# Will this change to a Trainium2 kernel pass its check?

The kernel runs 3 model parts in a row (lintf, moonenc, read2) on the 8 cores of one Trainium2 chip. It is written with Tile and Bass and kept as a source tree under src/, which a build step joins into one file. The check builds it, runs it in the instruction-level simulator with the race detector on, and compares the outputs with a reference. The source before the change passes.

## The change

~~~diff
--- a/src/common/arena.py
+++ b/src/common/arena.py
@@ -5,7 +5,7 @@
     for name, size in sizes:
         ZONES[name] = (at, size)
         at += size
-_lay([("const", 4608), ("turnw", 37440), ("table", 55296), ("read", 13120),
+_lay([("const", 6656), ("turnw", 37440), ("table", 55296), ("read", 13120),
       ("wo", 16384), ("mlp", 16384), ("qkv", 8192), ("x", 12288), ("norm", 12288), ("hid", 6144), ("keep", 28256)])
 END = max(a + n for a, n in ZONES.values())
 class Zone:
--- a/src/common/consts.py
+++ b/src/common/consts.py
@@ -9,7 +9,7 @@
         self.pick = z.put("pick", [P, 176], BF)
         self.ones = z.put("ones", [P, P], BF)
         self.half = z.put("half", [P, 1], F32)
-        self.raw = z.put("raw", [P, 64], BF)
+        self.vec = z.put("vec", [P, 1024], BF)
         self.cols = z.put("cols", [P, 64], F32)
         self.bv = z.put("bv", [P, P], BF)
         self.rows = z.put("rows", [P, 1024], BF)
--- /dev/null
+++ b/src/common/vectors.py
@@ -0,0 +1,13 @@
+from src.common.names import AF
+def turn(pe, c, psum, at, n, width, blocks):
+    src = c.vec[at : at + n, :width].rearrange("v (p j) -> v j p", j=blocks)
+    step = n + n % 2
+    for j in range(blocks):
+        out = psum[: width // blocks, j * step : j * step + n]
+        last = pe.transpose(out, src[:, j, :], c.ident[at : at + n, at : at + n])
+    return last
+def out(act, cols, psum, n, blocks):
+    step = n + n % 2
+    src = psum[:, : blocks * step].rearrange("p (j v) -> p j v", v=step)[:, :, :n]
+    return act.activation(cols.rearrange("p (j v) -> p j v", v=n), src, AF.Copy)
+
--- a/src/lintf/config.py
+++ b/src/lintf/config.py
@@ -6,8 +6,8 @@
 NEXT, LATE_N = 416, 304
 LATE = ((5, "act"), (7, "act"), (6, "act"), (5, "act"), (7, "dve"), (6, "act"), (5, "dve"), (7, "act"), (6, "dve"), (5, "act"), (7, "dve"), (5, "act"))
 LATE_WINDOWS = (range(0, 4), range(4, 12))
-G_A, B_A, B_QK, G_M, B_M, B_UP = 0, 8, 16, 18, 26, 34
-EARLY = 18
-NEG_B, B_ONE = 54, 56
-ROW_O, ROW_D = 0, 32
+G_A, B_A, G_M, B_M = ([4 * j + v for j in range(8)] for v in range(4))
+B_UP = 48
+VEC, VEC_UP = 0, 64
+ROW_O, ROW_D, ROW_QK = 0, 32, 96
 
--- a/src/lintf/loads.py
+++ b/src/lintf/loads.py
@@ -1,8 +1,9 @@
 import concourse.bass as bass
 from src.common.names import P
 from src.lintf import config as C
-def _col(c, ins, name, at, n):
-    return c.raw[:, at : at + n], ins[name].rearrange("(p j) -> p j", p=P)
+def _row(tile, partition, vector, at=0):
+    n = vector.shape[-1]
+    return tile[partition : partition + 1, at : at + n], vector[None, :]
 def own(L, ins, pid):
     rows = ins["x"].rearrange("(i s r) c -> s i r c", s=8, r=16)[bass.ds(pid, 1)]
     return {"l.xo": (L.xo[:], rows.rearrange("s i r c -> (s i) r c"))}
@@ -13,22 +14,18 @@
     out = {f"l.x{i}": (L.x[:, i, :], x[i * P : (i + 1) * P, :]) for i in range(C.TILES)}
     for n, w in (("q", L.wq), ("k", L.wk), ("v", L.wv)):
         out["l.w" + n] = w[:], ins["w_" + n].rearrange(by_dim, j=8)
-    out |= {
-        "l.g_a": _col(c, ins, "g_a", C.G_A, 8),
-        "l.b_a": _col(c, ins, "b_a", C.B_A, 8),
-        "l.b_q": _col(c, ins, "b_q", C.B_QK, 1),
-        "l.b_k": _col(c, ins, "b_k", C.B_QK + 1, 1),
+    for n, name in enumerate(("g_a", "b_a", "g_m", "b_m")):
+        out["l." + name] = _row(c.vec, C.VEC + n, ins[name])
+    return out | {
+        "l.b_q": _row(c.rows, C.ROW_QK, ins["b_q"]),
+        "l.b_k": _row(c.rows, C.ROW_QK, ins["b_k"], P),
         "l.b_v": (c.bv[:], ins["b_v"][:].partition_broadcast(P)),
-    }
-    return out | {
-        "l.b_o": (c.rows[C.ROW_O : C.ROW_O + 1, :], ins["b_o"][None, :]),
+        "l.b_o": _row(c.rows, C.ROW_O, ins["b_o"]),
         "l.wo0": (L.wo[:, :4, :], wo[:, :4, :]),
         "l.wo1": (L.wo[:, 4:, :], wo[:, 4:, :]),
-        "l.g_m": _col(c, ins, "g_m", C.G_M, 8),
-        "l.b_m": _col(c, ins, "b_m", C.B_M, 8),
-        "l.b_mup": _col(c, ins, "b_mup", C.B_UP, 4),
+        "l.b_mup": _row(c.vec, C.VEC_UP, ins["b_mup"]),
         "l.wu": (L.wu[:], ins["w_mup"].rearrange(by_dim, j=8)),
         "l.wd": (L.wd[:], ins["w_mdown"].rearrange(by_dim, j=4)),
-        "l.b_mdown": (c.rows[C.ROW_D : C.ROW_D + 1, :], ins["b_mdown"][None, :]),
+        "l.b_mdown": _row(c.rows, C.ROW_D, ins["b_mdown"]),
     }
 
--- a/src/lintf/merge.py
+++ b/src/lintf/merge.py
@@ -1,13 +1,9 @@
-from src.common import banks, exchange, mm, norm
+from src.common import banks, exchange, mm, norm, vectors
 from src.common.names import AF, OP
 from src.common.stream import RING
 from src.lintf import config as C
+from src.moonenc import config as MC
 from src.order import N
-def vectors(K):
-    pool, c, M = K.pool, K.c, K.lm
-    for n in ("g_m", "b_m", "b_mup"):
-        pool.wait_ge(K.ring[N["l." + n] % RING], 16 * (N["l." + n] // RING + 1))
-    pool.tensor_copy(c.cols[:, C.G_M : C.B_UP + 4], c.raw[:, C.G_M : C.B_UP + 4]).then_inc(M.po3, 1)
 def residual(K):
     pe, L, c = K.pe, K.l, K.c
     pe.wait_ge(K.lm.ac2, 7)
@@ -17,6 +13,16 @@
         at = slice(512 * n, 512 * n + 512)
         pairs = [(c.ident[:96, :96], L.xo[:, at]), (c.ones[0:1, :96], c.rows[C.ROW_O : C.ROW_O + 1, at])]
         mm.chain(pe, banks.bank(K.pairs, n)[:96, :], pairs, stop=False)
+def columns(K):
+    pe, act, c = K.pe, K.act, K.c
+    for n in ("l.b_mup", "m.g_a0", "m.g_m0", "m.g_a1", "m.g_m1"):
+        pe.wait_ge(K.ring[N[n] % RING], 16 * (N[n] // RING + 1))
+    up, gains = banks.half(K.pairs, 6)[:, :8], banks.half(K.pairs, 6)[: MC.KP, 16:32]
+    vectors.turn(pe, c, up, C.VEC_UP, 1, 512, 4)
+    vectors.turn(pe, c, gains, MC.VEC, 4, MC.D, MC.KB).then_inc(K.vec, 1)
+    act.wait_ge(K.vec, 3)
+    vectors.out(act, c.cols[:, C.B_UP : C.B_UP + 4], up, 1, 4).then_inc(K.vec, 1)
+    vectors.out(act, c.cols[: MC.KP, MC.GAIN : MC.GAIN + 16], gains, 4, MC.KB).then_inc(K.vec, 1)
 def sums(K):
     pe, L, M = K.pe, K.l, K.lm
     pe.wait_ge(M.land_mix, 16)
@@ -39,7 +45,7 @@
     dve.tensor_scalar(mv[:, 1:2], mv[:, 1:2], C.EPS, None, OP.add).then_inc(M.dv3, 1)
     pool.wait_ge(M.dv3, 3)
     norm.inverse(pool, rstd, mv[:, 1:2], K.c.half[:96]).then_inc(M.po3, 1)
-    dve.wait_ge(M.po3, 2)
+    dve.wait_ge(M.po3, 1)
     norm.minus(dve, nmr, mv[:, 0:1], rstd).then_inc(M.dv3, 1)
     norm.center(dve, L.xh2[:, :512], half[0], mv[:, 0:1], rstd).then_inc(M.dv3, 1)
     act.wait_ge(M.dv3, 4)
@@ -56,7 +62,7 @@
     act.wait_ge(M.pe3, 4)
     for j in range(8):
         src = banks.half(K.pairs, 2 + j // 5)[:, (j % 5) * 96 : (j % 5 + 1) * 96].rearrange("p (i r) -> p i r", r=16)
-        gain, bias = c[:, C.G_M + j : C.G_M + j + 1], c[:, C.B_M + j : C.B_M + j + 1]
+        gain, bias = c[:, C.G_M[j] : C.G_M[j] + 1], c[:, C.B_M[j] : C.B_M[j] + 1]
         if j < 5:
             dve.tensor_scalar(L.h2[:, :, j, :], src, gain, bias, OP.mult, OP.add).then_inc(M.dv3, 1)
         else:
--- a/src/lintf/mlp.py
+++ b/src/lintf/mlp.py
@@ -20,6 +20,7 @@
             out = acc[:, k * n * P : (k + 1) * n * P].rearrange("p (i s r) -> p i s r", i=n, r=16)
             last = mm.chain(pe, out, [(L.wu[:, j, :].rearrange("p (c m) -> p m c", m=4)[:, m, :], rows[:, j]) for j in range(8)])
         last.then_inc(M.up, 1)
+        act.wait_ge(K.vec, 5)
         act.wait_ge(M.up, g + 1)
         for k in range(2):
             m = 2 * (g % 2) + k
--- a/src/lintf/norm1.py
+++ b/src/lintf/norm1.py
@@ -1,17 +1,16 @@
-from src.common import banks, mm, norm
+from src.common import banks, mm, norm, vectors
 from src.common.names import AF, OP
 from src.common.stream import RING
 from src.lintf import config as C
 from src.order import N
-def vectors(K):
-    pool, c, M = K.pool, K.c, K.lm
-    for n in ("g_a", "b_a", "b_q", "b_k"):
-        pool.wait_ge(K.ring[N["l." + n] % RING], 16 * (N["l." + n] // RING + 1))
-    pool.tensor_copy(c.cols[:, : C.EARLY], c.raw[:, : C.EARLY]).then_inc(M.po1, 1)
-    pool.wait_ge(M.po1, 4)
-    b = c.cols[:, C.B_QK : C.B_QK + 2]
-    pool.tensor_scalar(c.cols[:, C.NEG_B : C.NEG_B + 2], b, -1.0, None, OP.mult).then_inc(M.po1, 1)
-    pool.tensor_scalar(c.cols[:, C.B_ONE : C.B_ONE + 2], b, 1.0, None, OP.add).then_inc(M.po1, 1)
+def columns(K):
+    pe, act, c = K.pe, K.act, K.c
+    for n in ("g_a", "b_a", "g_m", "b_m"):
+        pe.wait_ge(K.ring[N["l." + n] % RING], 16 * (N["l." + n] // RING + 1))
+    psum = banks.half(K.pairs, 3)
+    vectors.turn(pe, c, psum, C.VEC, 4, C.D, 8).then_inc(K.vec, 1)
+    act.wait_ge(K.vec, 1)
+    vectors.out(act, c.cols[:, :32], psum, 4, 8).then_inc(K.vec, 1)
 def stats(K, i):
     dve, L, M, n = K.dve, K.l, K.lm, N[f"l.x{i}"]
     dve.wait_ge(K.ring[n % RING], 16 * (n // RING + 1))
@@ -27,11 +26,9 @@
         dve.tensor_scalar(var, var, C.EPS, None, OP.add).then_inc(M.dv1, 1)
         pool.wait_ge(M.dv1, 4 * i + 3)
         norm.inverse(pool, rstd, var, K.c.half[:]).then_inc(M.po1, 1)
-        if i == 2:
-            vectors(K)
         if i < 5:
             stats(K, i + 1)
-        dve.wait_ge(M.po1, i + 1 if i < 3 else i + 4)
+        dve.wait_ge(M.po1, i + 1)
         if i < 3:
             norm.minus(dve, L.nmr[:, i : i + 1], mean, rstd).then_inc(M.dv1, 1)
             act.wait_ge(M.dv1, 4 * i + 5)
@@ -56,16 +53,17 @@
 def block(K, g, j):
     c = K.c.cols
     src = banks.half(K.pairs, j // 2)[:, (j % 2) * C.HALF : (j % 2 + 1) * C.HALF]
-    return K.l.hT[:, j, g * C.HALF : (g + 1) * C.HALF], src, c[:, C.G_A + j : C.G_A + j + 1], c[:, C.B_A + j : C.B_A + j + 1]
+    return K.l.hT[:, j, g * C.HALF : (g + 1) * C.HALF], src, c[:, C.G_A[j] : C.G_A[j] + 1], c[:, C.B_A[j] : C.B_A[j] + 1]
 def out_act(K, g, blocks):
     act, M = K.act, K.lm
-    act.wait_ge(M.po1, 4)
+    act.wait_ge(K.vec, 2)
     act.wait_ge(M.pe1, 3 if g == 0 else 9)
     for j in blocks:
         dst, src, gain, bias = block(K, g, j)
         act.activation(dst, src, AF.Identity, scale=gain, bias=bias).then_inc(M.ac1, 1)
 def out_dve(K, g, blocks):
     dve, M = K.dve, K.lm
+    dve.wait_ge(K.vec, 2)
     dve.wait_ge(M.pe1, 9)
     for j in blocks:
         dst, src, gain, bias = block(K, g, j)
--- a/src/lintf/program.py
+++ b/src/lintf/program.py
@@ -17,6 +17,7 @@
     def spin(bank, count):
         warm.spin(K.pe, K.c.ident, banks.bank(K.pairs, bank), count)
     start(K)
+    norm1.columns(K)
     spin(4, 10)
     norm1.rows(K)
     for i in range(3):
@@ -32,7 +33,6 @@
     project.sums(K, 1)
     project.elu_act(K, 1)
     project.elu_dve(K, 1)
-    merge.vectors(K)
     tables(K)
     mix.scores(K, lambda count: spin(6, count))
     mix.masked(K)
@@ -41,6 +41,7 @@
     mix.divided(K)
     mix.turned(K, lambda count: spin(5, count))
     merge.residual(K)
+    merge.columns(K)
     spin(5, 12)
     merge.sums(K)
     spin(5, 10)
--- a/src/lintf/project.py
+++ b/src/lintf/project.py
@@ -15,19 +15,24 @@
     pe, L, M = K.pe, K.l, K.lm
     q, k, v = (banks.bank(K.pairs, b)[:, : C.HALF] for b in BANKS[g])
     at = slice(g * C.HALF, (g + 1) * C.HALF)
+    row = slice(C.ROW_QK, C.ROW_QK + 1)
+    ones = K.c.ones[row, :].unsqueeze(1).to_broadcast([1, 3, P])
     if g == 0:
-        for n in ("wq", "wk", "wv"):
+        for n in ("b_q", "b_k", "wq", "wk", "wv"):
             pe.wait_ge(K.ring[N["l." + n] % RING], 16 * (N["l." + n] // RING + 1))
     steps = [(j, s) for j in range(C.KB) for s in "qkv"] if g == 0 else [(j, s) for s in "qkv" for j in range(C.KB)]
     for j, s in steps:
         start, stop = j == 0, j == C.KB - 1
         if g == 1 and start and s != "q":
             pe.wait_ge(M.dv1, 29 if s == "k" else 30)
+        if start and s != "v":
+            out, at_row = (q, 0) if s == "q" else (k, P)
+            pe.matmul(out.rearrange("p (i t) -> p i t", i=3), K.c.rows[row, at_row : at_row + P], ones, start=True, stop=False)
         if s == "q":
             wait_block(K, g, j)
-            last = pe.matmul(q, L.wq[:, j, :], L.hT[:, j, at], start=start, stop=stop)
+            last = pe.matmul(q, L.wq[:, j, :], L.hT[:, j, at], start=False, stop=stop)
         elif s == "k":
-            last = pe.matmul(k, L.wk[:, j, :], L.hT[:, j, at], start=start, stop=stop)
+            last = pe.matmul(k, L.wk[:, j, :], L.hT[:, j, at], start=False, stop=stop)
         else:
             for i in range(3):
                 tok = slice(g * C.HALF + i * P, g * C.HALF + (i + 1) * P)
@@ -35,14 +40,13 @@
         if stop:
             last.then_inc(M.pe1, 1)
 def elu_act(K, g):
-    act, L, M, c = K.act, K.l, K.lm, K.c.cols
-    act.wait_ge(M.po1, 6)
+    act, L, M = K.act, K.l, K.lm
     for n in range(2):
         act.wait_ge(M.pe1, 4 + n if g == 0 else 10 + n)
         if g == 1:
             act.wait_ge(M.dv1, 29 + n)
         src = banks.bank(K.pairs, BANKS[g][n])[:, : C.HALF]
-        act.activation(L.e[:, n, :], src, AF.Relu, scale=-1.0, bias=c[:, C.NEG_B + n : C.NEG_B + n + 1]).then_inc(M.ac1, 1)
+        act.activation(L.e[:, n, :], src, AF.Relu, scale=-1.0).then_inc(M.ac1, 1)
     for n in range(2):
         act.wait_ge(M.ac1, 12 + 8 * g + n)
         act.activation(L.e[:, n, :], L.e[:, n, :], AF.Exp, scale=-1.0).then_inc(M.ac1, 1)
@@ -52,7 +56,7 @@
     for n, out in enumerate((L.qT, L.kT)):
         dve.wait_ge(M.ac1, 14 + 8 * g + n)
         src = banks.bank(K.pairs, BANKS[g][n])[:, : C.HALF]
-        dve.scalar_tensor_tensor(out[:, at], src, c.cols[:, C.B_ONE + n : C.B_ONE + n + 1], L.e[:, n, :], OP.add, OP.max).then_inc(M.dv1, 1)
+        dve.scalar_tensor_tensor(out[:, at], src, 1.0, L.e[:, n, :], OP.add, OP.max).then_inc(M.dv1, 1)
     dve.wait_ge(M.pe1, 6 if g == 0 else 12)
     if g == 0:
         dve.wait_ge(K.ring[N["l.b_v"] % RING], 16 * (N["l.b_v"] // RING + 1))
--- a/src/moonenc/config.py
+++ b/src/moonenc/config.py
@@ -4,7 +4,7 @@
 SCALE = 0.138675049
 UP = (5, 5, 3)
 ON_ACT = (1, 4)
-GAIN = 38
+GAIN, VEC = 32, 32
 ROW = 64
 PE_A, AC_A, DV_A, PO_A = 5, 5, 12, 1
 PE_B, AC_B, DV_B = 3, 1, 4
--- a/src/moonenc/loads.py
+++ b/src/moonenc/loads.py
@@ -7,13 +7,12 @@
         out["m." + name] = c.turn_raw[:, n, :], rows.rearrange("s i r c -> (s i) r c")
     return out
 def loads(M, c, ins):
-    def gain(name, l, at):
-        return c.raw[: C.KP, at : at + 4], ins[name][l].rearrange("(p b) -> p b", b=4)
     by_dim = "(p b) c -> p b c"
     out = {"m.b_dn": (c.rows[C.ROW : C.ROW + 1, : 2 * C.D], ins["b_down"][:, :].rearrange("l c -> (l c)")[None, :])}
     for l in range(2):
-        for n, at in (("g_a", 0), ("g_m", 4)):
-            out[f"m.{n}{l}"] = gain(n, l, C.GAIN + 8 * l + at)
+        for k, n in enumerate(("g_a", "g_m")):
+            row = C.VEC + 2 * l + k
+            out[f"m.{n}{l}"] = c.vec[row : row + 1, : C.D], ins[n][l : l + 1, :]
         for n in "qkvo":
             out[f"m.w{n}{l}"] = M.w[n][:], ins["w_" + n][l].rearrange(by_dim, b=4)
         out[f"m.up{l}"] = M.up[: C.KP], ins["w_up"][l].rearrange(by_dim, b=4)
--- a/src/moonenc/mlp.py
+++ b/src/moonenc/mlp.py
@@ -26,7 +26,7 @@
     dve.wait_ge(T.dvC, dv0 + 2)
     meanwhile()
     normed.rows(K, M.x[:], T.dvC, T.poC, l * C.PO_C, dv0 + 2)
-    normed.turned(K, M.hM, C.GAIN + 8 * l + 4, 1, T.peC, T.acC, T.dvC, pe0 + 2, l * C.AC_C, dv0 + 2)
+    normed.turned(K, M.hM, C.GAIN + 2 * l + 1, 1, T.peC, T.acC, T.dvC, pe0 + 2, l * C.AC_C, dv0 + 2)
 def hidden(K, l):
     pe, act, M, T = K.pe, K.act, K.m, K.mm
     wait_load(K, f"up{l}")
--- a/src/moonenc/normed.py
+++ b/src/moonenc/normed.py
@@ -27,7 +27,8 @@
         engine.wait_ge(pe, pe0 + n + 1)
         for b in range(2):
             src, dst = bank[: C.KP, b * C.OWN : (b + 1) * C.OWN], out[: C.KP, 2 * n + b, :]
-            g = K.c.cols[: C.KP, gain + 2 * n + b : gain + 2 * n + b + 1]
+            at = gain + 4 * (2 * n + b)
+            g = K.c.cols[: C.KP, at : at + 1]
             if n == 0:
                 K.dve.tensor_scalar(dst, src, g, None, OP.mult).then_inc(mark, 1)
             else:
--- a/src/moonenc/program.py
+++ b/src/moonenc/program.py
@@ -8,7 +8,7 @@
 def prepare(K):
     K.pool.memset(K.m.hM[96:, 3, :], 1.0).then_inc(K.mm.vec, 1)
     for n, t in enumerate((K.m.qT, K.m.kT)):
-        K.pool.wait_ge(K.mm.vec, 4 + n)
+        K.pool.wait_ge(K.mm.vec, 3 + n)
         K.pool.memset(t[:], 0.0).then_inc(K.mm.vec, 1)
 def run(K):
     M, T = K.m, K.mm
@@ -17,7 +17,7 @@
     K.pool.wait_ge(K.lm.sent, 16 * 9)
     K.pool.sem_inc(T.vec, 1)
     for e in (K.pe, K.act, K.dve):
-        e.wait_ge(T.vec, 7)
+        e.wait_ge(T.vec, 6)
     fill.wait_all(K, K.pe, WINDOWS[0].stop)
     for l in range(2):
         K.dve.wait_ge(K.lm.y if l == 0 else T.dvC, 1 if l == 0 else C.DV_C)
@@ -27,7 +27,7 @@
         else:
             fill.window(K, WINDOWS[3])
             spin(4, 5)
-        normed.turned(K, M.hT, C.GAIN + 8 * l, 0, T.peA, T.acA, T.dvA, l * C.PE_A, l * C.AC_A, l * C.DV_A)
+        normed.turned(K, M.hT, C.GAIN + 2 * l, 0, T.peA, T.acA, T.dvA, l * C.PE_A, l * C.AC_A, l * C.DV_A)
         spin(4, 2)
         project.sums(K, l)
         project.turn_by_position(K, l)
--- a/src/moonenc/project.py
+++ b/src/moonenc/project.py
@@ -5,9 +5,8 @@
 from src.order import N
 def tables(K):
     pool, c, M = K.pool, K.c, K.mm
-    for n in ("g_a0", "g_m0", "g_a1", "g_m1", "cos", "sin"):
+    for n in ("cos", "sin"):
         pool.wait_ge(K.ring[N["m." + n] % RING], 16 * (N["m." + n] // RING + 1))
-    pool.tensor_copy(c.cols[: C.KP, C.GAIN : C.GAIN + 16], c.raw[: C.KP, C.GAIN : C.GAIN + 16]).then_inc(M.vec, 1)
     pool.tensor_scalar(c.turn[:, 0], c.turn_raw[:], C.SCALE, None, OP.mult).then_inc(M.vec, 1)
     pool.tensor_copy(c.turn[:, 1], c.turn_raw[:]).then_inc(M.vec, 1)
 def sums(K, l):
@@ -31,7 +30,7 @@
     src = qk[:, :, :, :32].rearrange("p t h (m two) -> p two t h m", two=2)
     dst = M.qkv[:, :, 0:2, :32].rearrange("p h t (m two) -> p two t h m", two=2)
     cos, sin = (K.c.turn[:, :, n, :].unsqueeze(2).to_broadcast([C.OWN, 2, 8, 16]) for n in range(2))
-    dve.wait_ge(T.vec, 3)
+    dve.wait_ge(T.vec, 2)
     dve.wait_ge(T.acA, ac0 + 4)
     for n, (part, table) in enumerate(((0, cos), (1, sin), (1, cos), (0, sin))):
         dve.tensor_tensor(M.tmp[:, n], src[:, part], table, OP.mult).then_inc(T.dvA, 1)
--- a/src/order.py
+++ b/src/order.py
@@ -1,7 +1,7 @@
-EARLY = ("l.g_a", "l.b_a", "l.b_q", "l.b_k")
+EARLY = ("l.g_a", "l.b_a", "l.g_m", "l.b_m")
 FIRST = (
-    "l.x0", "l.x1", "l.x2", "l.x3", "l.x4", "l.x5", "l.wq", "l.wk", "l.wv", "l.b_v",
-    "l.b_o", "l.wo0", "l.wo1", "l.g_m", "l.b_m", "l.b_mup", "l.wu", "l.wd", "l.b_mdown",
+    "l.x0", "l.x1", "l.x2", "l.x3", "l.x4", "l.x5", "l.b_q", "l.b_k", "l.wq", "l.wk", "l.wv", "l.b_v",
+    "l.b_o", "l.wo0", "l.wo1", "l.b_mup", "l.wu", "l.wd", "l.b_mdown",
     "m.g_a0", "m.g_m0", "m.g_a1", "m.g_m1", "m.b_dn",
 )
 OWN = ("l.xo", "m.cos", "m.sin")
--- a/src/schedule.py
+++ b/src/schedule.py
@@ -21,7 +21,7 @@
     nc = tc.nc
     K = SimpleNamespace(tc=tc, nc=nc, pe=nc.tensor, act=nc.scalar, dve=nc.vector, pool=nc.gpsimd, sp=nc.sync)
     K.pairs, K.ring, K.c = banks.place(nc), stream.ring(tc), Consts(nc)
-    K.made, K.end, K.end2, K.gone, K.gone2 = (tc.alloc_semaphore(n) for n in ("made", "end", "end2", "gone", "gone2"))
+    K.made, K.vec, K.end, K.end2, K.gone, K.gone2 = (tc.alloc_semaphore(n) for n in ("made", "vec", "end", "end2", "gone", "gone2"))
     K.l, K.lm = LintfPlan(nc), LintfMarks(tc)
     K.m, K.mm = MoonencPlan(nc, K.l.y), MoonencMarks(tc)
     K.r, K.rm = Read2Plan(nc, K.m.y), Read2Marks(tc)
~~~

## Review

The change loads the lintf and moonenc gains and several lintf biases as rows and turns most of these rows on the tensor engine. Which bytes do const's tiles take?

~~~text
$ cat -n src/common/consts.py | sed -n '1,31p'
1	from concourse.masks import make_identity
2	from src.common.arena import Zone
3	from src.common.names import AX, BF, F32, OP, P, ROWS
4	class Consts:
5	    def __init__(self, nc):
6	        z = Zone(nc, "const", "c")
7	        self.ident = z.put("ident", [P, P], BF)
8	        self.mask = z.put("mask", [P, P], BF)
9	        self.pick = z.put("pick", [P, 176], BF)
10	        self.ones = z.put("ones", [P, P], BF)
11	        self.half = z.put("half", [P, 1], F32)
12	        self.raw = z.put("raw", [P, 64], BF)
13	        self.cols = z.put("cols", [P, 64], F32)
14	        self.bv = z.put("bv", [P, P], BF)
15	        self.rows = z.put("rows", [P, 1024], BF)
16	        self.turn_raw = z.put("turn_raw", [96, 2, 16], BF)
17	        self.turn = z.put("turn", [96, 2, 2, 16], F32)
18	    def make(self, pool, made):
19	        pool.memset(self.ones[:], 1.0)
20	        pool.memset(self.half[:], -0.5).then_inc(made, 1)
21	        pool.memset(self.ident[:], 0.0).then_inc(made, 1)
22	        pool.wait_ge(made, 2)
23	        pool.affine_select(out=self.ident[:], in_=self.ident[:], compare_op=OP.not_equal, fill=1.0, base=0, pattern=[[-1, P]], channel_multiplier=1).then_inc(made, 1)
24	        pool.memset(self.mask[:], 1.0).then_inc(made, 1)
25	        pool.wait_ge(made, 4)
26	        pool.affine_select(out=self.mask[:], in_=self.mask[:], compare_op=OP.is_ge, fill=0.0, base=0, pattern=[[1, P]], channel_multiplier=-1).then_inc(made, 1)
27	        pool.memset(self.pick[:], 0.0).then_inc(made, 1)
28	    def picker(self, nc, made):
29	        nc.vector.wait_ge(made, 6)
30	        with nc.allow_low_precision("a sum of zeros and a single one is exact"):
31	            nc.vector.tensor_reduce(self.pick[:, 80 : 80 + ROWS], self.ident[:].rearrange("p (s r) -> p r s", r=ROWS), AX.X, OP.add).then_inc(made, 1)
~~~

How does Zone.put place a tile, and does the zone check the tiles' sum?

~~~text
$ cat -n src/common/arena.py | sed -n '8,24p'
8	_lay([("const", 4608), ("turnw", 37440), ("table", 55296), ("read", 13120),
9	      ("wo", 16384), ("mlp", 16384), ("qkv", 8192), ("x", 12288), ("norm", 12288), ("hid", 6144), ("keep", 28256)])
10	END = max(a + n for a, n in ZONES.values())
11	class Zone:
12	    def __init__(self, nc, zone, layer, span=None):
13	        self.nc, self.layer, (self.start, self.size) = nc, layer, ZONES[zone]
14	        self.size = span or self.size
15	        self.at = 0
16	    def put(self, name, shape, dtype, at=None):
17	        at = self.at if at is None else at
18	        n = 1
19	        for d in shape[1:]:
20	            n *= d
21	        n *= 4 if "32" in str(dtype) else 2
22	        assert at % 32 == 0 and at + n <= self.size, (name, at, n, self.size)
23	        self.at = at + (n + 31) // 32 * 32
24	        return self.nc.alloc_sbuf_tensor_at(f"{self.layer}_{name}", list(shape), dtype, offset=self.start + at)
~~~

Const's tiles end at 6080 bytes with vec of 2048 (256, 256, 352, 256, 32, 2048, 256, 256, 2048, 64, 256), below 6656. In src/lintf/norm1.py, which PSUM halves take the turned blocks, and which waits hold them?

~~~text
$ cat -n src/lintf/norm1.py | sed -n '1,72p'
1	from src.common import banks, mm, norm
2	from src.common.names import AF, OP
3	from src.common.stream import RING
4	from src.lintf import config as C
5	from src.order import N
6	def vectors(K):
7	    pool, c, M = K.pool, K.c, K.lm
8	    for n in ("g_a", "b_a", "b_q", "b_k"):
9	        pool.wait_ge(K.ring[N["l." + n] % RING], 16 * (N["l." + n] // RING + 1))
10	    pool.tensor_copy(c.cols[:, : C.EARLY], c.raw[:, : C.EARLY]).then_inc(M.po1, 1)
11	    pool.wait_ge(M.po1, 4)
12	    b = c.cols[:, C.B_QK : C.B_QK + 2]
13	    pool.tensor_scalar(c.cols[:, C.NEG_B : C.NEG_B + 2], b, -1.0, None, OP.mult).then_inc(M.po1, 1)
14	    pool.tensor_scalar(c.cols[:, C.B_ONE : C.B_ONE + 2], b, 1.0, None, OP.add).then_inc(M.po1, 1)
15	def stats(K, i):
16	    dve, L, M, n = K.dve, K.l, K.lm, N[f"l.x{i}"]
17	    dve.wait_ge(K.ring[n % RING], 16 * (n // RING + 1))
18	    norm.moments(dve, L.st[:, i % 2], L.x[:, i, :], C.D).then_inc(M.dv1, 1)
19	def rows(K):
20	    dve, pool, act, L, M = K.dve, K.pool, K.act, K.l, K.lm
21	    stats(K, 0)
22	    for i in range(C.TILES):
23	        mv, mean, var, rstd = L.mv[:, i], L.mv[:, i, 0:1], L.mv[:, i, 1:2], L.rstd[:, i : i + 1]
24	        dve.wait_ge(M.dv1, max(4 * i, 1))
25	        dve.bn_aggr(mv, L.st[:, i % 2]).then_inc(M.dv1, 1)
26	        dve.wait_ge(M.dv1, 4 * i + 2)
27	        dve.tensor_scalar(var, var, C.EPS, None, OP.add).then_inc(M.dv1, 1)
28	        pool.wait_ge(M.dv1, 4 * i + 3)
29	        norm.inverse(pool, rstd, var, K.c.half[:]).then_inc(M.po1, 1)
30	        if i == 2:
31	            vectors(K)
32	        if i < 5:
33	            stats(K, i + 1)
34	        dve.wait_ge(M.po1, i + 1 if i < 3 else i + 4)
35	        if i < 3:
36	            norm.minus(dve, L.nmr[:, i : i + 1], mean, rstd).then_inc(M.dv1, 1)
37	            act.wait_ge(M.dv1, 4 * i + 5)
38	            norm.center_act(act, L.xh[:, i, :], L.x[:, i, :], L.nmr[:, i : i + 1], rstd).then_inc(M.ac1, 1)
39	        else:
40	            dve.wait_ge(M.pe1, i - 2)
41	            norm.center(dve, L.xh[:, i % 3, :], L.x[:, i, :], mean, rstd).then_inc(M.dv1, 1)
42	def turns(K, tiles):
43	    pe, L, M = K.pe, K.l, K.lm
44	    for i in tiles:
45	        if i < 3:
46	            pe.wait_ge(M.ac1, i + 1)
47	        else:
48	            pe.wait_ge(M.dv1, min(4 * i + 5, 24))
49	        x = L.xh[:, i % 3, :].rearrange("p (c j) -> p j c", j=8)
50	        for b in range(4):
51	            if i == 3:
52	                pe.wait_ge(M.ac1, 2 * b + 5)
53	            out = banks.half(K.pairs, b)[:, :768].rearrange("p (j i c) -> p j i c", j=2, i=3)
54	            last = mm.turn(pe, K.c.ident, [(out[:, j, i % 3, :], x[:, 2 * b + j, :]) for j in range(2)])
55	        last.then_inc(M.pe1, 1)
56	def block(K, g, j):
57	    c = K.c.cols
58	    src = banks.half(K.pairs, j // 2)[:, (j % 2) * C.HALF : (j % 2 + 1) * C.HALF]
59	    return K.l.hT[:, j, g * C.HALF : (g + 1) * C.HALF], src, c[:, C.G_A + j : C.G_A + j + 1], c[:, C.B_A + j : C.B_A + j + 1]
60	def out_act(K, g, blocks):
61	    act, M = K.act, K.lm
62	    act.wait_ge(M.po1, 4)
63	    act.wait_ge(M.pe1, 3 if g == 0 else 9)
64	    for j in blocks:
65	        dst, src, gain, bias = block(K, g, j)
66	        act.activation(dst, src, AF.Identity, scale=gain, bias=bias).then_inc(M.ac1, 1)
67	def out_dve(K, g, blocks):
68	    dve, M = K.dve, K.lm
69	    dve.wait_ge(M.pe1, 9)
70	    for j in blocks:
71	        dst, src, gain, bias = block(K, g, j)
72	        dve.tensor_scalar(dst, src, gain, bias, OP.mult, OP.add).then_inc(M.dv1, 1)
~~~

In norm1, turns waits for M.ac1 i+1 for tiles 0 to 2 and for M.dv1 from tile 3 on. In src/lintf/project.py, which banks take q, k and v, and which waits hold the first product in each?

~~~text
$ cat -n src/lintf/project.py | sed -n '1,63p'
1	from src.common import banks
2	from src.common.names import AF, OP, P
3	from src.common.stream import RING
4	from src.lintf import config as C
5	from src.order import N
6	BANKS = ((4, 5, 6), (7, 4, 5))
7	def wait_block(K, g, j):
8	    if g == 0:
9	        K.pe.wait_ge(K.lm.ac1, 4 + j)
10	    elif j < 4:
11	        K.pe.wait_ge(K.lm.ac1, 16 + j)
12	    else:
13	        K.pe.wait_ge(K.lm.dv1, 21 + j)
14	def sums(K, g):
15	    pe, L, M = K.pe, K.l, K.lm
16	    q, k, v = (banks.bank(K.pairs, b)[:, : C.HALF] for b in BANKS[g])
17	    at = slice(g * C.HALF, (g + 1) * C.HALF)
18	    if g == 0:
19	        for n in ("wq", "wk", "wv"):
20	            pe.wait_ge(K.ring[N["l." + n] % RING], 16 * (N["l." + n] // RING + 1))
21	    steps = [(j, s) for j in range(C.KB) for s in "qkv"] if g == 0 else [(j, s) for s in "qkv" for j in range(C.KB)]
22	    for j, s in steps:
23	        start, stop = j == 0, j == C.KB - 1
24	        if g == 1 and start and s != "q":
25	            pe.wait_ge(M.dv1, 29 if s == "k" else 30)
26	        if s == "q":
27	            wait_block(K, g, j)
28	            last = pe.matmul(q, L.wq[:, j, :], L.hT[:, j, at], start=start, stop=stop)
29	        elif s == "k":
30	            last = pe.matmul(k, L.wk[:, j, :], L.hT[:, j, at], start=start, stop=stop)
31	        else:
32	            for i in range(3):
33	                tok = slice(g * C.HALF + i * P, g * C.HALF + (i + 1) * P)
34	                last = pe.matmul(v[:, i * P : (i + 1) * P], L.hT[:, j, tok], L.wv[:, j, :], start=start and i == 0, stop=stop, skip_group_check=True)
35	        if stop:
36	            last.then_inc(M.pe1, 1)
37	def elu_act(K, g):
38	    act, L, M, c = K.act, K.l, K.lm, K.c.cols
39	    act.wait_ge(M.po1, 6)
40	    for n in range(2):
41	        act.wait_ge(M.pe1, 4 + n if g == 0 else 10 + n)
42	        if g == 1:
43	            act.wait_ge(M.dv1, 29 + n)
44	        src = banks.bank(K.pairs, BANKS[g][n])[:, : C.HALF]
45	        act.activation(L.e[:, n, :], src, AF.Relu, scale=-1.0, bias=c[:, C.NEG_B + n : C.NEG_B + n + 1]).then_inc(M.ac1, 1)
46	    for n in range(2):
47	        act.wait_ge(M.ac1, 12 + 8 * g + n)
48	        act.activation(L.e[:, n, :], L.e[:, n, :], AF.Exp, scale=-1.0).then_inc(M.ac1, 1)
49	def elu_dve(K, g):
50	    dve, L, M, c = K.dve, K.l, K.lm, K.c
51	    at = slice(g * C.HALF, (g + 1) * C.HALF)
52	    for n, out in enumerate((L.qT, L.kT)):
53	        dve.wait_ge(M.ac1, 14 + 8 * g + n)
54	        src = banks.bank(K.pairs, BANKS[g][n])[:, : C.HALF]
55	        dve.scalar_tensor_tensor(out[:, at], src, c.cols[:, C.B_ONE + n : C.B_ONE + n + 1], L.e[:, n, :], OP.add, OP.max).then_inc(M.dv1, 1)
56	    dve.wait_ge(M.pe1, 6 if g == 0 else 12)
57	    if g == 0:
58	        dve.wait_ge(K.ring[N["l.b_v"] % RING], 16 * (N["l.b_v"] // RING + 1))
59	    src = banks.bank(K.pairs, BANKS[g][2])[:, : C.HALF].rearrange("p (i h e) -> p i h e", i=3, h=2)
60	    for h in range(2):
61	        bias = c.bv[:, 64 * h : 64 * h + 64].unsqueeze(1).to_broadcast([P, 3, 64])
62	        last = dve.tensor_tensor(L.va[:, 3 * g : 3 * g + 3, h, 0:64], src[:, :, h, :], bias, OP.add)
63	    last.then_inc(M.dv1, 1)
~~~

q, k and v take banks 4, 5, 6 then 7, 4, 5. In src/common/banks.py, which bytes does half give, and does half(pairs, 3) share a bank with bank 3?

~~~text
$ cat -n src/common/banks.py | sed -n '1,7p'
1	from src.common.names import BF, F32, P
2	def place(nc):
3	    return [nc.alloc_psum_tensor(f"pair{k}", [P, 2, 512], F32) for k in range(4)]
4	def bank(pairs, k):
5	    return pairs[k // 2][:, k % 2, :]
6	def half(pairs, k):
7	    return pairs[k // 2][:, k % 2, :].bitcast(BF)
~~~

Bank k is a 2048-byte half of pair k//2. In src/lintf/merge.py, which waits and banks surround the new columns call between residual and sums?

~~~text
$ cat -n src/lintf/merge.py | sed -n '1,74p'
1	from src.common import banks, exchange, mm, norm
2	from src.common.names import AF, OP
3	from src.common.stream import RING
4	from src.lintf import config as C
5	from src.order import N
6	def vectors(K):
7	    pool, c, M = K.pool, K.c, K.lm
8	    for n in ("g_m", "b_m", "b_mup"):
9	        pool.wait_ge(K.ring[N["l." + n] % RING], 16 * (N["l." + n] // RING + 1))
10	    pool.tensor_copy(c.cols[:, C.G_M : C.B_UP + 4], c.raw[:, C.G_M : C.B_UP + 4]).then_inc(M.po3, 1)
11	def residual(K):
12	    pe, L, c = K.pe, K.l, K.c
13	    pe.wait_ge(K.lm.ac2, 7)
14	    for n in ("xo", "b_o"):
15	        pe.wait_ge(K.ring[N["l." + n] % RING], 16 * (N["l." + n] // RING + 1))
16	    for n in range(2):
17	        at = slice(512 * n, 512 * n + 512)
18	        pairs = [(c.ident[:96, :96], L.xo[:, at]), (c.ones[0:1, :96], c.rows[C.ROW_O : C.ROW_O + 1, at])]
19	        mm.chain(pe, banks.bank(K.pairs, n)[:96, :], pairs, stop=False)
20	def sums(K):
21	    pe, L, M = K.pe, K.l, K.lm
22	    pe.wait_ge(M.land_mix, 16)
23	    for n in ("wo0", "wo1"):
24	        pe.wait_ge(K.ring[N["l." + n] % RING], 16 * (N["l." + n] // RING + 1))
25	    for n in range(2):
26	        at = slice(512 * n, 512 * n + 512)
27	        mm.chain(pe, banks.bank(K.pairs, n)[:96, :], [(L.mixA[:, r, :], L.wo[:, r, at]) for r in range(8)], start=False).then_inc(M.pe3, 1)
28	def normed(K):
29	    dve, act, pool, L, M = K.dve, K.act, K.pool, K.l, K.lm
30	    half = [banks.bank(K.pairs, n)[:96, :] for n in range(2)]
31	    st, mv, rstd, nmr = L.st[:96, 0], L.mv[:96, 0], L.rstd[:96, 0:1], L.nmr[:96, 0:1]
32	    for n in range(2):
33	        dve.wait_ge(M.pe3, 1 + n)
34	        last = norm.moments(dve, st[:, n : n + 1], half[n], 512)
35	    last.then_inc(M.dv3, 1)
36	    dve.wait_ge(M.dv3, 1)
37	    dve.bn_aggr(mv, st).then_inc(M.dv3, 1)
38	    dve.wait_ge(M.dv3, 2)
39	    dve.tensor_scalar(mv[:, 1:2], mv[:, 1:2], C.EPS, None, OP.add).then_inc(M.dv3, 1)
40	    pool.wait_ge(M.dv3, 3)
41	    norm.inverse(pool, rstd, mv[:, 1:2], K.c.half[:96]).then_inc(M.po3, 1)
42	    dve.wait_ge(M.po3, 2)
43	    norm.minus(dve, nmr, mv[:, 0:1], rstd).then_inc(M.dv3, 1)
44	    norm.center(dve, L.xh2[:, :512], half[0], mv[:, 0:1], rstd).then_inc(M.dv3, 1)
45	    act.wait_ge(M.dv3, 4)
46	    norm.center_act(act, L.xh2[:, 512:], half[1], nmr, rstd).then_inc(M.ac3, 1)
47	def turned(K):
48	    pe, act, dve, L, M, c = K.pe, K.act, K.dve, K.l, K.lm, K.c.cols
49	    pe.wait_ge(M.dv3, 5)
50	    pe.wait_ge(M.ac3, 1)
51	    x = L.xh2[:].rearrange("p (c j) -> p j c", j=8)
52	    for n, blocks in enumerate((range(5), range(5, 8))):
53	        out = banks.half(K.pairs, 2 + n)
54	        mm.turn(pe, K.c.ident, [(out[:, (j % 5) * 96 : (j % 5 + 1) * 96], x[:, j, :]) for j in blocks]).then_inc(M.pe3, 1)
55	    dve.wait_ge(M.pe3, 3)
56	    act.wait_ge(M.pe3, 4)
57	    for j in range(8):
58	        src = banks.half(K.pairs, 2 + j // 5)[:, (j % 5) * 96 : (j % 5 + 1) * 96].rearrange("p (i r) -> p i r", r=16)
59	        gain, bias = c[:, C.G_M + j : C.G_M + j + 1], c[:, C.B_M + j : C.B_M + j + 1]
60	        if j < 5:
61	            dve.tensor_scalar(L.h2[:, :, j, :], src, gain, bias, OP.mult, OP.add).then_inc(M.dv3, 1)
62	        else:
63	            act.activation(L.h2[:, :, j, :], src, AF.Identity, scale=gain, bias=bias).then_inc(M.ac3, 1)
64	    act.wait_ge(M.dv3, 5)
65	    for n in range(2):
66	        act.activation(L.x2[:, 512 * n : 512 * n + 512], banks.bank(K.pairs, n)[:96, :], AF.Copy).then_inc(M.ac3, 1)
67	def spread(K):
68	    pool, L, M = K.pool, K.l, K.lm
69	    pool.wait_ge(M.dv3, 10)
70	    pool.wait_ge(M.ac3, 4)
71	    for p, (i, n) in enumerate(C.PIECES):
72	        dst = L.h2A[:, p].rearrange("p s i j r -> p s (i j r)")
73	        src = L.h2[:, i : i + n].rearrange("p i j r -> p (i j r)")
74	        exchange.gather(pool, dst, src, getattr(M, f"land_h{p}"), M.sent, "R p f -> S p R f")
~~~

residual waits for M.ac2 7. In src/lintf/mix.py, who reads and writes bank 6 before merge.columns, and what does M.ac2 7 mean?

~~~text
$ cat -n src/lintf/mix.py | sed -n '1,80p'
1	from src.common import banks, exchange, mm
2	from src.common.names import AF, OP, P
3	from src.lintf import config as C
4	def scores(K, spin):
5	    pe, L, M = K.pe, K.l, K.lm
6	    pe.wait_ge(M.dv1, 33)
7	    for b, tiles in ((0, range(4)), (2, range(4, 6))):
8	        for i in tiles:
9	            tok = slice(i * P, (i + 1) * P)
10	            at = (i - tiles[0]) * P
11	            for h in range(2):
12	                rows = slice(64 * h, 64 * h + 64)
13	                out = banks.bank(K.pairs, b + h)[:, at : at + P]
14	                m = pe.matmul(out, L.kT[rows, tok], L.qT[rows, tok], start=True, stop=True, skip_group_check=True)
15	                if i == tiles[-1]:
16	                    m.then_inc(M.pe2, 1)
17	    out = banks.half(K.pairs, 4)
18	    mm.turn(pe, K.c.ident, [(out[:, c * P : (c + 1) * P], L.kT[:, c * P : (c + 1) * P]) for c in range(5)]).then_inc(M.pe2, 1)
19	    spin(3)
20	def masked(K):
21	    dve, L, M = K.dve, K.l, K.lm
22	    for n, (h, first, tiles) in enumerate(((0, 0, 4), (1, 0, 4), (0, 4, 2), (1, 4, 2))):
23	        dve.wait_ge(M.pe2, n + 1)
24	        src = banks.bank(K.pairs, n)[:, : tiles * P].rearrange("p (i t) -> p i t", t=P)
25	        mask = K.c.mask[:].unsqueeze(1).to_broadcast([P, tiles, P])
26	        dve.tensor_tensor(L.A[:, h, first : first + tiles, :], src, mask, OP.mult).then_inc(M.dv2, 1)
27	def states(K):
28	    pe, act, L, M = K.pe, K.act, K.l, K.lm
29	    act.wait_ge(M.pe2, 5)
30	    act.activation(L.ktok[:].rearrange("p c e -> p (c e)"), banks.half(K.pairs, 4)[:, : 5 * P], AF.Copy).then_inc(M.ac2, 1)
31	    pe.wait_ge(M.ac2, 1)
32	    pe.wait_ge(M.dv1, 34)
33	    for n, (bank, slots) in enumerate(((5, range(3)), (6, range(3, 5)))):
34	        for s in slots:
35	            out = banks.bank(K.pairs, bank)[:, (s - slots[0]) * 130 : (s - slots[0] + 1) * 130]
36	            last = mm.chain(pe, out, [(L.ktok[:, c, :], L.va[:, c].rearrange("p h e -> p (h e)")) for c in range(s + 1)])
37	        last.then_inc(M.pe2, 1)
38	        act.wait_ge(M.pe2, 6 + n)
39	        src = banks.bank(K.pairs, bank)[:, : len(slots) * 130].rearrange("p (s e) -> p s e", e=130)
40	        for h in range(2):
41	            rows, cols = slice(64 * h, 64 * h + 64), slice(65 * h, 65 * h + 65)
42	            act.activation(L.state[rows, slots[0] : slots[-1] + 1, cols], src[rows, :, cols], AF.Copy).then_inc(M.ac2, 1)
43	def outputs(K, spin):
44	    pe, L, M = K.pe, K.l, K.lm
45	    for g in range(2):
46	        pe.wait_ge(M.dv2, 2 + 2 * g)
47	        for i in range(3 * g, 3 * g + 3):
48	            tok = slice(i * P, (i + 1) * P)
49	            out = banks.bank(K.pairs, 7 if g == 0 else 4)[:, (i % 3) * 130 : (i % 3 + 1) * 130]
50	            if i in (1, 4):
51	                pe.wait_ge(M.ac2, 3 if i == 1 else 5)
52	            for h in range(2):
53	                last = mm.chain(pe, out[:, 65 * h : 65 * h + 65], [(L.A[:, h, i, :], L.va[:, i, h, :])], start=h == 0, stop=i == 0)
54	            if i:
55	                last = mm.chain(pe, out, [(L.qT[:, tok], L.state[:, i - 1, :])], start=False)
56	        last.then_inc(M.pe2, 1)
57	    spin(2)
58	def divided(K):
59	    dve, L, M = K.dve, K.l, K.lm
60	    for g in range(2):
61	        dve.wait_ge(M.pe2, 8 + g)
62	        tiles = slice(3 * g, 3 * g + 3)
63	        out = banks.bank(K.pairs, 7 if g == 0 else 4)[:, :390].rearrange("p (i h e) -> p i h e", i=3, h=2)
64	        den = L.den[:, tiles, :]
65	        dve.tensor_scalar(den, out[:, :, :, 64], 1e-6, None, OP.add).then_inc(M.dv2, 1)
66	        dve.wait_ge(M.dv2, 5 + 3 * g)
67	        dve.reciprocal(den, den).then_inc(M.dv2, 1)
68	        dve.wait_ge(M.dv2, 6 + 3 * g)
69	        mix = L.mix[:, tiles, :].rearrange("p i (h e) -> p i h e", h=2)
70	        dve.tensor_tensor(mix, out[:, :, :, 0:64], den.unsqueeze(3).to_broadcast([P, 3, 2, 64]), OP.mult).then_inc(M.dv2, 1)
71	def turned(K, spin):
72	    pe, act, pool, L, M = K.pe, K.act, K.pool, K.l, K.lm
73	    for g in range(2):
74	        pe.wait_ge(M.dv2, 7 + 3 * g)
75	        out = banks.half(K.pairs, g)
76	        mm.turn(pe, K.c.ident, [(out[:, n * P : (n + 1) * P], L.mix[:, 3 * g + n, :]) for n in range(3)]).then_inc(M.pe2, 1)
77	        spin(2)
78	        act.wait_ge(M.pe2, 10 + g)
79	        dst = L.mixT[:, :, 3 * g : 3 * g + 3, :].rearrange("p s i r -> p i s r")
80	        act.activation(dst, out[:, : 3 * P].rearrange("p (i s r) -> p i s r", i=3, r=16), AF.Copy).then_inc(M.ac2, 1)
~~~

M.ac2 7 is past act's state copies, and scores waits for dv1 33, past the first half's read of v in bank 6 (dv1 31); the second half's read of v, in bank 5, raises 34. In docs, where do the pages state a rule for the first partition of an operand and for the size of SBUF?

~~~text
$ grep -rnE '[Bb]ase partition|[Ss]tart(ing)? partition|quadrant|[Ss]tart at partition|partition 96|multiple of 32|0, 32|192 ?KiB|224 ?KiB|229376|24 MiB' docs
(library or docs, not printed)
~~~

The docs give 229376 bytes of SBUF per partition, and 01-tensor-engine.md lines 431 to 433 say operands at 0, 32, 64 or 96 pick the row tile and that row tiles sharing a bank can collide. In lib/concourse, where do the simulator, race detector or matmul builder check row tiles that write one PSUM bank?

~~~text
$ grep -rnE '[Rr]ow.?tile|row_group|bank collision|collision|1004' lib/concourse
(library or docs, not printed)
~~~

race_detector.pyi line 47 names matmuls from different row tiles. When does the detector report two row tiles in one bank?

~~~text
$ cat -n lib/concourse/race_detector.pyi | sed -n '1,80p'
(library or docs, not printed)
~~~

race_detector.pyi lines 45 to 49 give, as a second case of PsumBankConflict, writes to a single bank by matmuls of two row tiles. merge.columns turns rows 64 and then 32 into bank 6. What else do the docs say of row tiles?

~~~text
$ grep -rnE '[Rr]ow[ -]til|PsumBankConflict|tile_position' docs
(library or docs, not printed)
~~~

02-tile.md line 171 counts matmuls of different row tiles into the same bank among the things Tile does not order, and asks the kernel for a wait or a drain. Does the tiling page state which row tile an operand takes?

~~~text
$ cat -n docs/trainium-docs/engines/01-tensor-engine.md | sed -n '385,440p'
(library or docs, not printed)
~~~

01-tensor-engine.md lines 431 to 439 show the row tile follows the operand's first partition, and that a transpose is a matmul. merge.columns turns rows 64 and then rows 32 to 35 into bank 6 with no wait between the two. Does the check report that pair as a bank conflict?

## Verdict

1. The change loads the lintf and moonenc gains and b_a, b_m and b_mup as rows and turns them on PE; b_q and b_k become rows that a matmul adds. merge.columns turns c.vec row 64 (b_mup) and then rows 32 to 35 (moonenc gains) into half(6), which banks.py makes bank 6.
2. Before, Pool copied raw into cols, so these vectors needed no PSUM.
3. Space: const ends at 6080 of 6656 bytes, and the arena likely ends at 228960, below the documented 229376.
4. Bank 3: turned tile 0 waits for M.ac1 1, which act raises after vectors.out. Bank 6: residual waits for M.ac2 7, past act's state copies. scores waits for dv1 33, past the read of v in bank 6 (dv1 31).
5. Counts: K.vec goes 1 PE, 2 act, 3 PE, 4 and 5 act. The po1, po3 and moonenc vec waits fall with the removed increments.
6. Values: columns 4j+v match the rows. The bias product precedes each q and k sum with start=True. dv1 29 still guards bank 4.
7. Weightiest: the first partition picks the row tile (01-tensor-engine.md line 431), so the turns use row tiles 64 and 32. Both write bank 6, back to back, and the lone increment follows the second. 02-tile.md line 171 leaves their order to the kernel, and race_detector.pyi lines 45 to 49 names this PsumBankConflict, a RaceCondition. It likely fires.
8. Still open: the wait chain from act to DVE for the moonenc gains was not read whole.

Forecast: data race.

## The check

~~~text
tile_stack_lintf_moonenc_read2.py: 41 modules, 1643 lines
E   concourse.bass_interp.WorkerRaceCondition: Worker process crashed during simulation: 1 (exit code 1), 2 (exit code 1), 3 (exit code 1), 4 (exit code 1), 5 (exit code 1), 6 (exit code 1), 7 (exit code 1), 8 (exit code 1)
E   Worker 1 raised bass_rust.PsumBankConflict: PSUM bank conflict (core 0): PE WRITE(pair3) and the earlier PE WRITE(pair3) both use PSUM bank 6, partitions 0-31, and nothing orders them: the earlier instruction is PE instruction #233 and engine PE is only synchronized with PE instructions through #223. PSUM collision: two Tensor Engine matmuls from different row tiles (stationary operands at SBUF partitions 64 and 32, tiling mode 32x128) write the same PSUM bank quadrant (partitions 0-127 and 0-103) without ordering. The PE array runs different row tiles of one tiling mode concurrently; on trn2 this is NRT error 1004 (PSUM_COLLISION) at 4 or more fp32 columns per matmul and silently wrong sums at 1-2 columns. Order the two with a semaphore wait, or put them on different banks. (neuron-cc's scheduler fences such pairs, in a pass concourse does not run; Tile serializes the accesses to each PSUM bank.)
E   Prior Instruction I-793 :  PE Matmult out=[dt.bfloat16@pair3_set+6:[[2048, 128], [1, 1]]] in=[dt.bfloat16@timed_kernel/c_ident_94_set+8256:[[128, 1], [1, 1]], dt.bfloat16@timed_kernel/c_vec_99_set+65539:[[1024, 1], [4, 128]]] start_tensor_calc=True stop_tensor_calc=True is_transpose=True tile_size=(32, 128) tile_position=(64, 0)  layer=timed_kernel
E   Current Instruction I-794 :  PE Matmult out=[dt.bfloat16@pair3_set+16:[[2048, 104], [1, 4]]] in=[dt.bfloat16@timed_kernel/c_ident_94_set+4128:[[128, 4], [1, 4]], dt.bfloat16@timed_kernel/c_vec_99_set+32768:[[1024, 4], [4, 104]]] start_tensor_calc=True stop_tensor_calc=True is_transpose=True tile_size=(32, 128) tile_position=(32, 0)  layer=timed_kernel
E   Prior WRITE AP: PhysicalAccessPattern(ap=[[2048, 128], [1, 1]], offset=7, dtype=dt.bfloat16, dynamic_ap_info=None, memref='pair3', memsetref='pair3_set', shape_register=None, bass_ap=None)
E   Current WRITE AP: PhysicalAccessPattern(ap=[[2048, 104], [1, 4]], offset=16, dtype=dt.bfloat16, dynamic_ap_info=None, memref='pair3', memsetref='pair3_set', shape_register=None, bass_ap=None)
E   Prior Instruction Traceback:
E     File "test_sim_stack_lintf_moonenc_read2.py", line 1161, in test_tile_stack_lintf_moonenc_read2
E       _rtest()
E     File "test_sim_stack_lintf_moonenc_read2.py", line 867, in test_tile_stack_lintf_moonenc_read2
E       _ret = tile_stack_lintf_moonenc_read2_kernel(tc, ins, outs)
E     File "src/main.py:12, in tile_stack_lintf_moonenc_read2_kernel
E       schedule__run(tc, ins, outs)
E     File "src/schedule.py:61, in schedule__run
E       lintf_program__run(K)
E     File "src/lintf/program.py:44, in lintf_program__run
E       lintf_merge__columns(K)
E     File "src/lintf/merge.py:21, in lintf_merge__columns
E       common_vectors__turn(pe, c, up, lintf_config__VEC_UP, 1, 512, 4)
E     File "src/common/vectors.py:7, in common_vectors__turn
E       last = pe.transpose(out, src[:, j, :], c.ident[at : at + n, at : at + n])
E   Current Instruction Traceback:
E     File "test_sim_stack_lintf_moonenc_read2.py", line 1161, in test_tile_stack_lintf_moonenc_read2
E       _rtest()
E     File "test_sim_stack_lintf_moonenc_read2.py", line 867, in test_tile_stack_lintf_moonenc_read2
E       _ret = tile_stack_lintf_moonenc_read2_kernel(tc, ins, outs)
E     File "src/main.py:12, in tile_stack_lintf_moonenc_read2_kernel
E       schedule__run(tc, ins, outs)
E     File "src/schedule.py:61, in schedule__run
E       lintf_program__run(K)
E     File "src/lintf/program.py:44, in lintf_program__run
E       lintf_merge__columns(K)
E     File "src/lintf/merge.py:22, in lintf_merge__columns
E       common_vectors__turn(pe, c, gains, moonenc_config__VEC, 4, moonenc_config__D, moonenc_config__KB).then_inc(K.vec, 1)
E     File "src/common/vectors.py:7, in common_vectors__turn
E       last = pe.transpose(out, src[:, j, :], c.ident[at : at + n, at : at + n])
E   (The other workers' errors are in this exception's `raised`, and on stderr.)
1 failed
~~~

## Finding the cause

The output answers yes: it names merge.py lines 21 and 22 as two unordered PE writes in bank 6, from row tiles 64 and 32. In src/lintf, which lines use a PSUM bank, and is bank 7 idle around merge.columns?

~~~text
$ grep -rnE 'banks\.(bank|half)\(|DOWN =|BANKS =|spin\([0-9]' src/lintf
src/lintf/norm1.py:10:    psum = banks.half(K.pairs, 3)
src/lintf/norm1.py:50:            out = banks.half(K.pairs, b)[:, :768].rearrange("p (j i c) -> p j i c", j=2, i=3)
src/lintf/norm1.py:55:    src = banks.half(K.pairs, j // 2)[:, (j % 2) * C.HALF : (j % 2 + 1) * C.HALF]
src/lintf/mix.py:13:                out = banks.bank(K.pairs, b + h)[:, at : at + P]
src/lintf/mix.py:17:    out = banks.half(K.pairs, 4)
src/lintf/mix.py:19:    spin(3)
src/lintf/mix.py:24:        src = banks.bank(K.pairs, n)[:, : tiles * P].rearrange("p (i t) -> p i t", t=P)
src/lintf/mix.py:30:    act.activation(L.ktok[:].rearrange("p c e -> p (c e)"), banks.half(K.pairs, 4)[:, : 5 * P], AF.Copy).then_inc(M.ac2, 1)
src/lintf/mix.py:35:            out = banks.bank(K.pairs, bank)[:, (s - slots[0]) * 130 : (s - slots[0] + 1) * 130]
src/lintf/mix.py:39:        src = banks.bank(K.pairs, bank)[:, : len(slots) * 130].rearrange("p (s e) -> p s e", e=130)
src/lintf/mix.py:49:            out = banks.bank(K.pairs, 7 if g == 0 else 4)[:, (i % 3) * 130 : (i % 3 + 1) * 130]
src/lintf/mix.py:57:    spin(2)
src/lintf/mix.py:63:        out = banks.bank(K.pairs, 7 if g == 0 else 4)[:, :390].rearrange("p (i h e) -> p i h e", i=3, h=2)
src/lintf/mix.py:75:        out = banks.half(K.pairs, g)
src/lintf/mix.py:77:        spin(2)
src/lintf/mlp.py:6:DOWN = (7, 0, 1)
src/lintf/mlp.py:17:        acc = banks.bank(K.pairs, 4 + g % 3)
src/lintf/mlp.py:38:    acc = banks.bank(K.pairs, DOWN[i % 3])[:, : C.NEXT]
src/lintf/mlp.py:59:    mm.chain(pe, banks.bank(K.pairs, 2)[:96, : C.NEXT], [(c.ones[row, :96], c.rows[row, : C.NEXT])], stop=False)
src/lintf/mlp.py:66:    m = mm.chain(pe, banks.bank(K.pairs, 2)[:96, : C.NEXT], pairs, start=False, stop=last)
src/lintf/mlp.py:73:    dve.tensor_tensor(L.y[:, : C.NEXT], banks.bank(K.pairs, 2)[:96, : C.NEXT], L.x2[:, : C.NEXT], OP.add).then_inc(M.y, 1)
src/lintf/project.py:6:BANKS = ((4, 5, 6), (7, 4, 5))
src/lintf/project.py:16:    q, k, v = (banks.bank(K.pairs, b)[:, : C.HALF] for b in BANKS[g])
src/lintf/project.py:48:        src = banks.bank(K.pairs, BANKS[g][n])[:, : C.HALF]
src/lintf/project.py:58:        src = banks.bank(K.pairs, BANKS[g][n])[:, : C.HALF]
src/lintf/project.py:63:    src = banks.bank(K.pairs, BANKS[g][2])[:, : C.HALF].rearrange("p (i h e) -> p i h e", i=3, h=2)
src/lintf/merge.py:15:        mm.chain(pe, banks.bank(K.pairs, n)[:96, :], pairs, stop=False)
src/lintf/merge.py:20:    up, gains = banks.half(K.pairs, 6)[:, :8], banks.half(K.pairs, 6)[: MC.KP, 16:32]
src/lintf/merge.py:33:        mm.chain(pe, banks.bank(K.pairs, n)[:96, :], [(L.mixA[:, r, :], L.wo[:, r, at]) for r in range(8)], start=False).then_inc(M.pe3, 1)
src/lintf/merge.py:36:    half = [banks.bank(K.pairs, n)[:96, :] for n in range(2)]
src/lintf/merge.py:59:        out = banks.half(K.pairs, 2 + n)
src/lintf/merge.py:64:        src = banks.half(K.pairs, 2 + j // 5)[:, (j % 5) * 96 : (j % 5 + 1) * 96].rearrange("p (i r) -> p i r", r=16)
src/lintf/merge.py:72:        act.activation(L.x2[:, 512 * n : 512 * n + 512], banks.bank(K.pairs, n)[:96, :], AF.Copy).then_inc(M.ac3, 1)
src/lintf/late.py:11:        acc = banks.bank(K.pairs, C.LATE[u][0])[:, : C.LATE_N]
src/lintf/late.py:34:        acc = banks.bank(K.pairs, 2 * pair + n)[:96, : C.LATE_N]
src/lintf/program.py:18:        warm.spin(K.pe, K.c.ident, banks.bank(K.pairs, bank), count)
src/lintf/program.py:21:    spin(4, 10)
src/lintf/program.py:25:        spin(7, 4 - i // 2)
src/lintf/program.py:37:    mix.scores(K, lambda count: spin(6, count))
src/lintf/program.py:40:    mix.outputs(K, lambda count: spin(5, count))
(45 lines in all)
~~~

What do the lines of merge.columns read exactly in the changed source, and which counts do they raise and wait for?

~~~text
$ cat -n src/lintf/merge.py | sed -n '7,34p'
7	def residual(K):
8	    pe, L, c = K.pe, K.l, K.c
9	    pe.wait_ge(K.lm.ac2, 7)
10	    for n in ("xo", "b_o"):
11	        pe.wait_ge(K.ring[N["l." + n] % RING], 16 * (N["l." + n] // RING + 1))
12	    for n in range(2):
13	        at = slice(512 * n, 512 * n + 512)
14	        pairs = [(c.ident[:96, :96], L.xo[:, at]), (c.ones[0:1, :96], c.rows[C.ROW_O : C.ROW_O + 1, at])]
15	        mm.chain(pe, banks.bank(K.pairs, n)[:96, :], pairs, stop=False)
16	def columns(K):
17	    pe, act, c = K.pe, K.act, K.c
18	    for n in ("l.b_mup", "m.g_a0", "m.g_m0", "m.g_a1", "m.g_m1"):
19	        pe.wait_ge(K.ring[N[n] % RING], 16 * (N[n] // RING + 1))
20	    up, gains = banks.half(K.pairs, 6)[:, :8], banks.half(K.pairs, 6)[: MC.KP, 16:32]
21	    vectors.turn(pe, c, up, C.VEC_UP, 1, 512, 4)
22	    vectors.turn(pe, c, gains, MC.VEC, 4, MC.D, MC.KB).then_inc(K.vec, 1)
23	    act.wait_ge(K.vec, 3)
24	    vectors.out(act, c.cols[:, C.B_UP : C.B_UP + 4], up, 1, 4).then_inc(K.vec, 1)
25	    vectors.out(act, c.cols[: MC.KP, MC.GAIN : MC.GAIN + 16], gains, 4, MC.KB).then_inc(K.vec, 1)
26	def sums(K):
27	    pe, L, M = K.pe, K.l, K.lm
28	    pe.wait_ge(M.land_mix, 16)
29	    for n in ("wo0", "wo1"):
30	        pe.wait_ge(K.ring[N["l." + n] % RING], 16 * (N["l." + n] // RING + 1))
31	    for n in range(2):
32	        at = slice(512 * n, 512 * n + 512)
33	        mm.chain(pe, banks.bank(K.pairs, n)[:96, :], [(L.mixA[:, r, :], L.wo[:, r, at]) for r in range(8)], start=False).then_inc(M.pe3, 1)
34	def normed(K):
~~~

The list shows bank 7 used in src/lintf by mix.outputs and divided before merge.columns and by mlp.down after it, and merge.py lines 20 to 25 stand as the change wrote them. Does moving the gains from bank 6 to bank 7 clear the conflict and let the check pass?

The message names PE instructions I-793 and I-794, two transposes that write pair3 in bank 6. They come from merge.py lines 21 and 22, which the change added. Line 21 turns c.vec row 64 and line 22 turns rows 32 to 35, so the stationary operands lie in row tiles 64 and 32 of tiling mode 32x128. Line 20 places both results in half(6). No wait stands between the calls, and line 22 carries the lone increment, so the PE array may run the two at once on the same bank quadrants. Bank 7 parts them: mix.turned waits for M.dv2 10, after divided's last read of bank 7, and mlp.down writes it next after waiting for M.hid, which act raises behind its read of the gains.

~~~diff
--- a/src/lintf/merge.py
+++ b/src/lintf/merge.py
@@ -17,7 +17,7 @@
     pe, act, c = K.pe, K.act, K.c
     for n in ("l.b_mup", "m.g_a0", "m.g_m0", "m.g_a1", "m.g_m1"):
         pe.wait_ge(K.ring[N[n] % RING], 16 * (N[n] // RING + 1))
-    up, gains = banks.half(K.pairs, 6)[:, :8], banks.half(K.pairs, 6)[: MC.KP, 16:32]
+    up, gains = banks.half(K.pairs, 6)[:, :8], banks.half(K.pairs, 7)[: MC.KP, :16]
     vectors.turn(pe, c, up, C.VEC_UP, 1, 512, 4)
     vectors.turn(pe, c, gains, MC.VEC, 4, MC.D, MC.KB).then_inc(K.vec, 1)
     act.wait_ge(K.vec, 3)
~~~

The bank conflict between the transposes of rows 64 and 32 should go, as each row tile has a bank of its own. K.vec keeps its counts 1 to 5, act still waits for 3, and the check likely passes with outputs equal to the reference.

~~~text
tile_stack_lintf_moonenc_read2.py: 41 modules, 1643 lines
Relative error of output 0 in the simulator: 3.094e-03
Relative error of output 1 in the simulator: 3.569e-03
Relative error of output 2 in the simulator: 8.937e-03
1 passed
~~~

## Why

In src/lintf/merge.py, the new columns function turned c.vec row 64 and then rows 32 to 35 on PE, and line 20 placed both results in PSUM bank 6. No wait stood between the two calls, and PE's lone K.vec increment there followed the second. The race detector raised PsumBankConflict for one transpose of each call, naming stationary operands at SBUF partitions 64 and 32 in tiling mode 32x128. Moving the gains to bank 7 made the check pass. That edit also moved them from columns 16 to 31 to columns 0 to 15, so the run alone does not separate the two, but the message names the bank. In these runs, transposes from row tiles 64 and 32 failed unordered in one bank and held in two.

Read before the verdict: src/common/consts.py:1-31, src/common/arena.py:8-24, src/lintf/norm1.py:1-72, src/lintf/project.py:1-63, src/common/banks.py:1-7, src/lintf/merge.py:1-74, src/lintf/mix.py:1-80, lib/concourse/race_detector.pyi:1-80, docs/trainium-docs/engines/01-tensor-engine.md:385-440.
